# Will this change to a Trainium2 kernel pass its check?

The kernel runs 4 model parts in a row (falcon, t5enc, olmo, t5dec) on the 8 cores of one Trainium2 chip. It is written with Tile and Bass and kept as a source tree under src/, which a build step joins into one file. The check builds it, runs it in the instruction-level simulator with the race detector on, and compares the outputs with a reference. The source before the change passes.

## The change

~~~diff
--- a/src/common/planner.py
+++ b/src/common/planner.py
@@ -116,8 +116,8 @@
             prev = self.op(f"{name}.{step}", ways, [prev or after, *deps], prio, opens=opens)
             first = first or prev
         return first, prev
-    def load(self, name, mbytes, loads, deps=(), prio=0, pace=None, lag=2.3, parts=False, after=None):
-        how = lambda: dict(after=after()) if after else {}
+    def load(self, name, mbytes, loads, deps=(), prio=0, pace=None, lag=2.3, parts=False, after=None, depth=None):
+        how = lambda: {**(dict(after=after()) if after else {}), **(dict(depth=depth) if depth else {})}
         emit = lambda: (self.stream.load_parts if parts else self.stream.load)(loads, **how())
         return self.op(name, {"sp": (load_us(mbytes), emit)}, deps, prio, lag=lag, pace=pace)
     def send(self, name, emit, deps, prio, lag):
--- a/src/common/stream.py
+++ b/src/common/stream.py
@@ -1,3 +1,5 @@
+from collections import Counter, deque
+from concourse import mybir
 from src.common.config import P
 from src.common.order import behind, see
 class Load:
@@ -13,24 +15,27 @@
     return vector.rearrange("(o c) -> o c", o=1)
 def on_all(vector):
     return vector.unsqueeze(0).broadcast_to((P, *vector.shape))
-def _one_run(src):
-    *outer, (step, size) = [tuple(dim) for dim in src.ap][1:]
-    for outer_step, outer_size in reversed(outer):
-        if outer_step != step * size:
-            return False
-        size *= outer_size
-    return True
+def pieces(out, src):
+    size = P * mybir.dt.size(out.dtype)
+    for n in out.shape[1:]:
+        size *= n
+    if out.shape[0] < P or size < 3 << 17:
+        return size, [(out, src)]
+    n = 2 if size < 3 << 18 else 4
+    starts = {2: (0, 64), 4: (0, 64, 32, 96)}[n]
+    return size // n, [(out[at : at + P // n], src[at : at + P // n]) for at in starts]
 class Stream:
-    RING, SIDE, DESC = 16, 4, 1024
+    RING, SIDE = 16, 4
+    FLIGHT = 1 << 20
     def __init__(self, tc):
         self.tc, self.nc = tc, tc.nc
         sems = lambda name, count: [tc.alloc_semaphore(f"{name}{n}") for n in range(count)]
         self.ring, self.side = sems("ring", self.RING), sems("side", self.SIDE)
         self.turn = {id(self.ring): 0, id(self.side): 0}
-    def load(self, loads, *, depth=RING, desc=DESC, gate=(), after=None):
+    def load(self, loads, *, depth=RING, flight=FLIGHT, gate=(), after=None):
         if gate:
             see(self.nc.sync, gate)
-        section = self._section(loads, self.nc.sync, self.ring, depth, desc)
+        section = self._section(loads, self.nc.sync, self.ring, depth, flight)
         if after is not None:
             behind(self.tc, section, after, "leave the DMA engines to what comes first")
         return section
@@ -40,26 +45,30 @@
             last = self.nc.sync.dma_start(out=out, in_=src)
         return last
     def aside(self, loads, queue):
-        return self._section(loads, queue, self.side, self.SIDE, self.DESC)
+        return self._section(loads, queue, self.side, self.SIDE, self.FLIGHT)
     def soft(self, out, in_):
         return self.nc.gpsimd.dma_start(out=out, in_=in_)
-    def _section(self, loads, queue, ring, depth, desc):
+    def _section(self, loads, queue, ring, depth, flight):
         first = self.turn[id(ring)]
         self.turn[id(ring)] = (first + len(loads)) % depth
-        turns = [(ring[(first + n) % depth], one) for n, one in enumerate(loads)]
-        ends = [one.ends() for one in loads]
-        count, done = {}, {}
-        for sem, one in turns:
-            count[sem.name] = count.get(sem.name, 0) + 16
+        sems = [ring[(first + n) % depth] for n in range(len(loads))]
+        work = [pieces(*one.ends()) for one in loads]
+        count, done = Counter(), {}
+        for sem, one, (_, parts) in zip(sems, loads, work):
+            count[sem.name] += 16 * len(parts)
             done[sem, count[sem.name]] = [one.tile]
         count.clear()
+        flying = deque()
         with self.tc.tile_critical(done=done, name="stream"):
             section = self.tc.active_crit_inst
-            for n, ((sem, _), (out, src)) in enumerate(zip(turns, ends)):
-                if count.get(sem.name):
+            for sem, (size, parts) in zip(sems, work):
+                if count[sem.name]:
                     queue.wait_ge(sem, count[sem.name])
-                how = dict(max_dma_last_dim=desc) if _one_run(src) else {}
-                queue.dma_start(out=out, in_=src, **how).then_inc(sem, 16)
-                count[sem.name] = count.get(sem.name, 0) + 16
+                for out, src in parts:
+                    while flying and sum(one[0] for one in flying) + size > flight:
+                        queue.wait_ge(*flying.popleft()[1:])
+                    queue.dma_start(out=out, in_=src).then_inc(sem, 16)
+                    count[sem.name] += 16
+                    flying.append((size, sem, count[sem.name]))
         return section
 
--- a/src/falcon/mlp.py
+++ b/src/falcon/mlp.py
@@ -8,7 +8,8 @@
 from src.falcon.start import column
 def _plan_parts(k, key, shape, src, name, deps, prio, pace):
     loads = k.filled_parts(f"{name}_", 4, shape, lambda part: lambda: by_blocks(src(part)), key)
-    ops = [k.load(f"{name}.{part}", 0.5, [one], deps, prio=prio, pace=pace) for part, one in enumerate(loads)]
+    how = dict(prio=prio, pace=pace, depth=2)
+    ops = [k.load(f"{name}.{part}", 0.5, [one], deps, **how) for part, one in enumerate(loads)]
     return [one.tile for one in loads], ops
 def plan_load_w_up(k, q, deps, prio, pace=None):
     def rows(i):
--- a/src/olmo/config.py
+++ b/src/olmo/config.py
@@ -10,7 +10,6 @@
 SM_SCALE = 0.088388348
 YC = CW // 2
 YW = YC + 2
-LOAD_DEPTH = 4
 def input_shard_spec():
     cols = (None, ALL8)
     return {
--- a/src/olmo/plan.py
+++ b/src/olmo/plan.py
@@ -1,7 +1,7 @@
 from src.common.arena import X_AT, Plan
 from src.common.config import CW, D, KB, KD, P, block
 from src.common.stream import Load, by_blocks, one_row
-from src.olmo.config import E, F, LOAD_DEPTH
+from src.olmo.config import E, F
 SBUF = dict(
     xT=0,
     w_q0=32, w_q1=36, w_k0=40, w_k1=44, w_v0=48, w_v1=52, ang4=56, comb=57,
@@ -40,7 +40,7 @@
         for h in range(2):
             loads.append(s.filled(f"{m}{h}", [P, 8, CW], src[h]))
             s.w |= {(m, 8 * h + k): loads[-1].tile[:, k, :] for k in range(8)}
-    s.stream.load(loads, depth=LOAD_DEPTH)
+    s.stream.load(loads)
 def wo_load(s):
     wo = s.filled("wo", [P, KD, CW], s.ins["w_o"].rearrange("(h e) n -> e h n", e=E))
     s.wo = wo.tile
@@ -56,11 +56,9 @@
             for r in range(lo, hi):
                 s.wgu[j, r], s.wgu_tile[j, r] = t[:, r - lo, :, :], t
     return loads
-def down_loads(s):
+def down_loads(s, qs):
     src = by_blocks(s.ins["w_down"])
-    loads = [s.filled(f"wd{q}", [P, 2, D], src[:, block(q, 2), :]) for q in range(4)]
-    s.wd = [one.tile for one in loads]
+    loads = [s.filled(f"wd{q}", [P, 2, D], src[:, block(q, 2), :]) for q in qs]
+    s.wd += [one.tile for one in loads]
     return loads
-def load_behind(s, gate, loads):
-    s.stream.load(loads, depth=LOAD_DEPTH, gate=[gate])
 
--- a/src/olmo/stages.py
+++ b/src/olmo/stages.py
@@ -10,7 +10,7 @@
 from src.olmo.ffn import down, down_late_last, finish_hidden, gate_up, gate_up_open
 from src.olmo.final import add_partials, fold, norm_and_add, rows_to_all, rows_to_rank0, square_rows
 from src.olmo.oproj import o_project, own_rows, own_sums, x_part, y_norm, y_part
-from src.olmo.plan import down_loads, first_loads, gate_up_loads, load_behind, plan, wo_load
+from src.olmo.plan import down_loads, first_loads, gate_up_loads, plan, wo_load
 from src.olmo.qkv import project, rope_tables, rotate, send_statistics, sum_squares, transpose_x
 from src.olmo.spreads import gain_rows, make_constants, make_late_constants, spread_angles, spread_gains
 class Decoder(Layer):
@@ -29,7 +29,7 @@
     s.v = [s.tile(f"v{i}", [P, CW]) for i in range(NT)]
     s.sm = [s.tile(f"sm{i}", [P, 8], F32) for i in range(NT)]
     s.sc, s.pr, s.pn, s.pts, s.x2ps, s.yn, s.gu, s.fs, s.gu_fresh = {}, {}, {}, {}, {}, {}, {}, {}, set()
-    s.wgu, s.wgu_tile = {}, {}
+    s.wgu, s.wgu_tile, s.wd = {}, {}, []
     s.qr = [s.tile(f"qr{i}", [P, CW], F32) for i in range(NT)]
     s.kr = [s.tile(f"kr{i}", [P, CW], F32) for i in range(NT)]
 def open_block(s):
@@ -53,6 +53,7 @@
     transpose_x(s, 1)
     v = s.vps = [s.bank("v", [P, CW], n=i) for i in range(NT)]
     load()
+    s.stream.load(wo_load(s))
     project(s, q[0], "w_q", 0, range(8, KD))
     sum_squares(s, q[0], 0, 0)
     for i in range(NT):
@@ -82,7 +83,7 @@
     act, dve = s.nc.scalar.copy, s.nc.vector.tensor_copy
     fill("statistics")
     qk_scales(s)
-    load_behind(s, s.ssq_all[:], wo_load(s) + gate_up_loads(s, (0, 1)))
+    s.stream.load(gate_up_loads(s, (0, 1)), gate=[s.ssq_all[:]])
     kh = [scale_keys(s, i, s.kr[i]) for i in range(NT)]
     qh = [scale_queries(s, i, s.qr[i]) for i in range(NT)]
     open_scores(s, 0)
@@ -118,7 +119,7 @@
     mt = mix_heads(s, 1)
     send_mix(s, 1, mt)
     make_late_constants(s)
-def output_projection(s, fill):
+def output_projection(s, fill, stores):
     s.ys = []
     fill("attended")
     x_part(s, 0)
@@ -130,7 +131,9 @@
             s.keep_warm(3, 6)
     fill("y")
     x_part(s, 1)
-    load_behind(s, s.y_all[0][:], gate_up_loads(s, (1, 2, 3, 4, 5, 6, 8)) + down_loads(s))
+    s.stream.load(gate_up_loads(s, (1, 2, 3, 4, 5, 6, 8)) + down_loads(s, range(2)), gate=[s.y_all[0][:]])
+    stores()
+    s.stream.load(down_loads(s, range(2, 4)))
     s.plan.leave(0)
     open_sum = s.x2ps[1, 0][:].rearrange("p a b -> p (a b)")
     keep_warm(s.nc, 1, open_sum, s.const.zeros, start=False, stop=False, skip_group_check=True)
--- a/src/schedule.py
+++ b/src/schedule.py
@@ -14,9 +14,8 @@
     ("olmo", olmo.early),
     ("t5enc", t5enc.rows),
     ("olmo", olmo.queries_keys_values, ("t5dec", t5dec.early_weight)),
-    ("t5enc", t5enc.stores),
     ("olmo", olmo.attention, ("t5dec", t5dec.fill)),
-    ("olmo", olmo.output_projection, ("t5dec", t5dec.fill)),
+    ("olmo", olmo.output_projection, ("t5dec", t5dec.fill), ("t5enc", t5enc.stores)),
     ("t5dec", t5dec.early),
     ("olmo", olmo.hidden),
     ("olmo", olmo.down_and_rows, ("t5dec", t5dec.fill), ("t5dec", t5dec.share)),
--- a/src/t5dec/config.py
+++ b/src/t5dec/config.py
@@ -18,9 +18,9 @@
         "w_gate": cols, "w_up": cols, "w_down": cols, "mem": ("hbm", None), "g_c": (ALL8,), "g_m": (ALL8,),
     }
 UNITS_EARLY = {
-    "statistics": "T0 T1 T2", "attended": "T3", "mix": "K0 *2", "y": "K1", "norm": "v0", "rows": "w0 K2",
+    "statistics": "T0 T1 T2", "attended": "T3", "mix": "K0 *2", "y": "K1", "norm": "", "rows": "K2 K3",
 }
-UNITS_B = "K3 X0 V1 V2 G0 V3 K4"
+UNITS_B = "V0 X0 V1 V2 G0 V3 K4"
 UNITS_C = ("K5", "K6 K7 V4 V5")
 UNITS_X = ("v6 w6", "v7 w7", "", "")
 WARM_K, WARM_S, WARM_V = 1, 5, 2
--- a/src/t5dec/plan.py
+++ b/src/t5dec/plan.py
@@ -33,9 +33,10 @@
 def source_loads(st):
     return [one for n in range(4) for one in mem(st, n)]
 def first_loads(st):
-    return square(st, "wcv") + row(st, "g_a", D) + square(st, "wq") + square(st, "wk") + square(st, "wv")
+    return row(st, "g_a", D) + square(st, "wq") + square(st, "wk") + square(st, "wv")
 def next_loads(st):
-    return row(st, "g_c", CW) + row(st, "g_m", CW) + square(st, "wo") + square(st, "wcq") + ffn(st, 0)
+    gains = row(st, "g_c", CW) + row(st, "g_m", CW)
+    return square(st, "wcv") + gains + square(st, "wo") + square(st, "wcq") + ffn(st, 0)
 def ffn(st, n):
     slots = lambda src: by_rows(st.ins[src])[:, 4 * n : 4 * n + 4, :]
     return [st.filled(f"{name}{n}", [P, 4, FL], slots(src)) for name, src in (("wg", "w_gate"), ("wu", "w_up"))]
--- a/src/t5dec/stages.py
+++ b/src/t5dec/stages.py
@@ -32,16 +32,13 @@
 def fill(st, wait):
     if wait == "mix":
         st.tile("kT", [P, 2, S])
-    if wait == "norm":
-        st.tile("v", [P, RT, CW])
     units(st, UNITS_EARLY[wait], wait if wait in UNIT_BANKS else "tail")
 def early(st):
     st.stream.load(first_loads(st))
 def share(st):
     share_tiles(st, range(OWN_TILES))
 def early_rest(st):
-    theirs = [st.t[f"memT{n}"][:] for n in range(OWN_TILES, RT)]
-    st.stream.load(next_loads(st), gate=theirs)
+    st.stream.load(next_loads(st), gate=st.prog.next_x.rows)
 def open_block(st):
     names = ("mix1_all", "u1_all", "u2_all")
     st.mix1_all, st.u1_all, st.u2_all = (st.tile(name, [P, KD, T]) for name in names)
@@ -58,6 +55,7 @@
 def self_attention(st):
     [st.x] = st.prog.next_x.rows
     own_columns(st.nc.gpsimd, st.tile("xs", [P, CW])[:], st.x, st.prog.pid(st.nc.gpsimd))
+    st.tile("v", [P, RT, CW])
     gains(st, "g_a", [P, KD], "o (p k) -> o k p")
     ssq = x_squares(st)
     x_transposed(st)
~~~

## Review

The diff rewrites Stream._section to split loads into pieces under a bytes-in-flight limit, drops the 4-deep OLMo ring, moves t5enc.stores into the output projection, and reorders T5 decoder units. First question: what does the present src/common/stream.py say about Load.ends, the ring turn, gates and the done map?

~~~text
$ cat -n src/common/stream.py | sed -n '1,70p'
1	from src.common.config import P
2	from src.common.order import behind, see
3	class Load:
4	    def __init__(self, tile, src, out=None):
5	        self.tile, self.src, self.out = tile, src, tile[:] if out is None else out
6	    def ends(self):
7	        return self.out, self.src() if callable(self.src) else self.src
8	def by_rows(matrix):
9	    return matrix.rearrange("(p k) c -> p k c", p=P)
10	def by_blocks(matrix):
11	    return matrix.rearrange("(k p) c -> p k c", p=P)
12	def one_row(vector):
13	    return vector.rearrange("(o c) -> o c", o=1)
14	def on_all(vector):
15	    return vector.unsqueeze(0).broadcast_to((P, *vector.shape))
16	def _one_run(src):
17	    *outer, (step, size) = [tuple(dim) for dim in src.ap][1:]
18	    for outer_step, outer_size in reversed(outer):
19	        if outer_step != step * size:
20	            return False
21	        size *= outer_size
22	    return True
23	class Stream:
24	    RING, SIDE, DESC = 16, 4, 1024
25	    def __init__(self, tc):
26	        self.tc, self.nc = tc, tc.nc
27	        sems = lambda name, count: [tc.alloc_semaphore(f"{name}{n}") for n in range(count)]
28	        self.ring, self.side = sems("ring", self.RING), sems("side", self.SIDE)
29	        self.turn = {id(self.ring): 0, id(self.side): 0}
30	    def load(self, loads, *, depth=RING, desc=DESC, gate=(), after=None):
31	        if gate:
32	            see(self.nc.sync, gate)
33	        section = self._section(loads, self.nc.sync, self.ring, depth, desc)
34	        if after is not None:
35	            behind(self.tc, section, after, "leave the DMA engines to what comes first")
36	        return section
37	    def load_parts(self, loads):
38	        for one in loads:
39	            out, src = one.ends()
40	            last = self.nc.sync.dma_start(out=out, in_=src)
41	        return last
42	    def aside(self, loads, queue):
43	        return self._section(loads, queue, self.side, self.SIDE, self.DESC)
44	    def soft(self, out, in_):
45	        return self.nc.gpsimd.dma_start(out=out, in_=in_)
46	    def _section(self, loads, queue, ring, depth, desc):
47	        first = self.turn[id(ring)]
48	        self.turn[id(ring)] = (first + len(loads)) % depth
49	        turns = [(ring[(first + n) % depth], one) for n, one in enumerate(loads)]
50	        ends = [one.ends() for one in loads]
51	        count, done = {}, {}
52	        for sem, one in turns:
53	            count[sem.name] = count.get(sem.name, 0) + 16
54	            done[sem, count[sem.name]] = [one.tile]
55	        count.clear()
56	        with self.tc.tile_critical(done=done, name="stream"):
57	            section = self.tc.active_crit_inst
58	            for n, ((sem, _), (out, src)) in enumerate(zip(turns, ends)):
59	                if count.get(sem.name):
60	                    queue.wait_ge(sem, count[sem.name])
61	                how = dict(max_dma_last_dim=desc) if _one_run(src) else {}
62	                queue.dma_start(out=out, in_=src, **how).then_inc(sem, 16)
63	                count[sem.name] = count.get(sem.name, 0) + 16
64	        return section
~~~

stream.py lines 51 to 63 show one outstanding DMA per ring semaphore within a section: count restarts at each section and line 60 waits before a semaphore is reused. The change puts up to four pieces on one semaphore and waits on intermediate counts. Where do lib/concourse and its stubs define tile_critical, its done map, and the race checks on semaphore waits?

~~~text
$ grep -rnE 'def tile_critical|semaphore race|SemaphoreRace|ambiguous|done=|done:|intermediate|partial incr|other increments|different increments' lib/concourse
(library or docs, not printed)
~~~

The grep pointed to lib/concourse/tile_rust.pyi line 849 for tile_critical with its done parameter and to lib/concourse/race_detector.pyi line 42 for the SemaphoreRace class. What does tile_rust.pyi say around line 849 on what done means, when its semaphores are cleared, and how two sections on one semaphore are ordered?

~~~text
$ cat -n lib/concourse/tile_rust.pyi | sed -n '846,924p'
(library or docs, not printed)
~~~

The stub at lines 849 to 855 gives the signature alone, so what done means and when semaphores are cleared was not shown. What do the pages in docs say on tile_critical, its done map, and on waits that partial increments of several DMAs can meet?

~~~text
$ grep -rnE 'done=|SemaphoreRace|semaphore race|tile_critical|wait_ge.*(DMA|dma|16)|(each|one|by 1) .*(of the )?16 .*(queue|engine|ring|increment)' docs
(library or docs, not printed)
~~~

The grep pointed to docs/trainium-docs/programming-models/02-tile.md lines 118 to 160: done values count from the entry of the section, and sections may share a semaphore. What do those lines require of shared semaphores?

~~~text
$ cat -n docs/trainium-docs/programming-models/02-tile.md | sed -n '116,172p'
(library or docs, not printed)
~~~

02-tile.md lines 147 to 169 say that values of done count from section entry, that a core's own increment on a listed semaphore waits for the complete count of the previous section, and that order among a body's own instructions is left to the kernel, with waits and drains. So on a shared, listed ring semaphore SP's increments of one section come after the full count of the section before. Do the docs state when the race detector refuses a wait below the sum of outstanding DMA increments on one semaphore?

~~~text
$ grep -rnE '[Rr]ace detect|detect_race|in flight.*(semaphore|wait_ge)|same semaphore|one semaphore|per-engine increment|(partial|out.of.order).*(increment|complet)|then_inc\(sem, 16\)' docs/trainium-docs
(library or docs, not printed)
~~~

The grep pointed to docs/trainium-docs/engines/05-dma-engines.md line 152: with two DMAs in flight on one semaphore, a wait for the first one's count can pass before that DMA has fully landed. The line did not show whether the detector refuses it. What does race_detector.pyi say on ambiguous counts?

~~~text
$ grep -rnE '.{12,}' lib/concourse/race_detector.pyi
(library or docs, not printed)
~~~

race_detector.pyi lines 41 to 49 name SemaphoreRace as a class but do not state its rule. The DMA page lines 145 to 156 describe then_inc(sem, 16) and two DMAs in flight on one semaphore. Does that passage say that the detector reports a wait on a partial count?

~~~text
$ cat -n docs/trainium-docs/engines/05-dma-engines.md | sed -n '127,160p'
(library or docs, not printed)
~~~

05-dma-engines.md lines 147 to 152 show that a count of 16 can mix increments of two DMAs in flight on one semaphore. Open hazards: that wait in _section; SP order of wo, gate-up and the first two down loads ahead of t5enc.stores; v and wcv placement. How do library comments describe the detector's rule for such waits?

~~~text
$ grep -rnE 'SemaphoreRace|([Ss]emaphore|wait_ge|wait value|increments?|in flight).*[Rr]ace detector|[Rr]ace detector.*([Ss]em|wait|increment|in flight|FIFO|queue)' lib/concourse
(library or docs, not printed)
~~~

The comment found at integration.py line 438 is about signals on a group barrier's semaphores, and the lines found state no rule for partial DMA counts; that hazard stays open. Next is SP order: at what offsets do wo, the gate-up tiles, the down tiles and xT lie in src/olmo/plan.py?

~~~text
$ cat -n src/olmo/plan.py | sed -n '1,66p'
1	from src.common.arena import X_AT, Plan
2	from src.common.config import CW, D, KB, KD, P, block
3	from src.common.stream import Load, by_blocks, one_row
4	from src.olmo.config import E, F, LOAD_DEPTH
5	SBUF = dict(
6	    xT=0,
7	    w_q0=32, w_q1=36, w_k0=40, w_k1=44, w_v0=48, w_v1=52, ang4=56, comb=57,
8	    prob0=32, prob1=33, qh0=35, kh0=35.5, qh1=36, kh1=36.5, wo=56,
9	    x2T=32, hT=40, part=44, yn0=44, yn1=48, late=56,
10	    w_gate=64, w_up=96,
11	    **{f"{name}{i}": 88 + 4 * i + n for i in range(2) for n, name in enumerate(("ca_q", "sa_q", "ca_k", "sa_k"))},
12	    rot_a=120, rot_b=121, qr0=122, qr1=123, kr0=124, kr1=125,
13	    mix_all1=132, part_all0=136,
14	    wd0=0, wd1=140, wd2=148, wd3=156,
15	)
16	LANDING = dict(y_all0=4160, y_all1=4160, y_own0=544, y_own1=544, ssq_all=512, part_all1=4 * KB)
17	BANKS = dict(
18	    xt=(4, 5, 6, 7), q=(0, 2), k=(1, 3), v=(4, 5), ang=3, gb=(1, 2), gm=7, st=6,
19	    tot=6, keys=(0, 4), queries=(1, 7), sc=((2, 3), (6, 0)), pt=((4, 1), (4, 5)), mx=((2, 3), (6, 7)),
20	    x2=((0, 1, 2, 3), (4, 5, 6, 7)), y=(4, 5), gu=range(8),
21	    dn=(((0,), (1,), (2,), (3,)), ((5,), (6,), (7, 2), (5, 3))),
22	    oss=(6, 0), ft=(7, 2), fo=(5, 1),
23	)
24	def plan():
25	    fixed, at = {name: int(at * KB) for name, at in SBUF.items()}, 180 * KB
26	    fixed["mix_all0"] = X_AT["t5dec"]
27	    for name, size in LANDING.items():
28	        fixed[name], at = at, at + size
29	    return Plan(fixed, [(16 * KB, 20 * KB), (at, 204 * KB + 896), (20 * KB, 31 * KB)], BANKS)
30	def first_loads(s):
31	    ins = s.ins
32	    s.grow, s.gm8, s.ang4 = s.tile("grow", [1, 3, CW]), s.tile("gm8", [8, CW]), s.tile("ang4", [64, 2, 4, 64])
33	    loads = [Load(s.grow, one_row(ins[m]), s.grow[:, j, :]) for j, m in enumerate(("g_qn", "g_kn", "g_a2"))]
34	    loads.append(Load(s.gm8, ins["g_m2"].rearrange("(b c) -> b c", b=8)))
35	    angles = lambda m: ins[m].rearrange("(a b) e -> a b e", b=4)
36	    loads += [Load(s.ang4, angles(m), s.ang4[:, j, :, :]) for j, m in enumerate(("cos", "sin"))]
37	    s.w = {}
38	    for m in ("w_q", "w_k", "w_v"):
39	        src = ins[m].rearrange("(h p k) n -> h p k n", p=P, k=8)
40	        for h in range(2):
41	            loads.append(s.filled(f"{m}{h}", [P, 8, CW], src[h]))
42	            s.w |= {(m, 8 * h + k): loads[-1].tile[:, k, :] for k in range(8)}
43	    s.stream.load(loads, depth=LOAD_DEPTH)
44	def wo_load(s):
45	    wo = s.filled("wo", [P, KD, CW], s.ins["w_o"].rearrange("(h e) n -> e h n", e=E))
46	    s.wo = wo.tile
47	    return [wo]
48	def gate_up_loads(s, cuts):
49	    loads = []
50	    views = [s.ins[m].rearrange("(r p i) n -> p r i n", p=P, i=2) for m in ("w_gate", "w_up")]
51	    for lo, hi in zip(cuts, cuts[1:]):
52	        for j, key in enumerate(("w_gate", "w_up")):
53	            name, src = f"w{'gu'[j]}{lo}", views[j][:, lo:hi, :, :]
54	            loads.append(s.filled(name, [P, hi - lo, 2, F], src, key=key, plus=lo * 4 * F))
55	            t = loads[-1].tile
56	            for r in range(lo, hi):
57	                s.wgu[j, r], s.wgu_tile[j, r] = t[:, r - lo, :, :], t
58	    return loads
59	def down_loads(s):
60	    src = by_blocks(s.ins["w_down"])
61	    loads = [s.filled(f"wd{q}", [P, 2, D], src[:, block(q, 2), :]) for q in range(4)]
62	    s.wd = [one.tile for one in loads]
63	    return loads
64	def load_behind(s, gate, loads):
65	    s.stream.load(loads, depth=LOAD_DEPTH, gate=[gate])
~~~

plan.py line 8 puts wo at 56 KB, line 7 puts ang4 at 56 KB and comb at 57 KB, so wo starts on ang4; other layers' tiles there were not shown. The change traces wo_load earlier, without the ssq_all gate. In src/olmo/stages.py, which calls lie between load() and the present load_behind?

~~~text
$ cat -n src/olmo/stages.py | sed -n '26,92p'
26	    s.xT = s.tile("xT", [P, KD, T])
27	    s.stat, s.rsc = s.tile("stat", [P, 4], F32), s.tile("rsc", [P, 4], F32)
28	    s.qT, s.kT = s.tile("qT", [P, H, T]), s.tile("kT", [P, H, T])
29	    s.v = [s.tile(f"v{i}", [P, CW]) for i in range(NT)]
30	    s.sm = [s.tile(f"sm{i}", [P, 8], F32) for i in range(NT)]
31	    s.sc, s.pr, s.pn, s.pts, s.x2ps, s.yn, s.gu, s.fs, s.gu_fresh = {}, {}, {}, {}, {}, {}, {}, {}, set()
32	    s.wgu, s.wgu_tile = {}, {}
33	    s.qr = [s.tile(f"qr{i}", [P, CW], F32) for i in range(NT)]
34	    s.kr = [s.tile(f"kr{i}", [P, CW], F32) for i in range(NT)]
35	def open_block(s):
36	    s.ex.settle_all()
37	    s.mix_all = [s.tile(f"mix_all{i}", [P, N_CORES, H, P]) for i in range(NT)]
38	    s.y_all = [s.tile(f"y_all{i}", [P, N_CORES, YW], F32) for i in range(NT)]
39	    s.y_own = [s.tile(f"y_own{i}", [P, YW], F32) for i in range(NT)]
40	    s.part_all0 = s.tile("part_all0", [P, N_CORES, CW])
41	    s.part_all1 = [s.tile(f"part_all1_{n}", [P, 512], key="part_all1", plus=n * KB) for n in range(4)]
42	    s.ex.open(16, [*s.mix_all, *s.y_all, *s.y_own, s.part_all0, *s.part_all1])
43	def queries_keys_values(s, load):
44	    start(s)
45	    s.ssq_all = s.tile("ssq_all", [4 * N_CORES, P], F32)
46	    s.ex.land(s.ssq_all)
47	    transpose_x(s, 0)
48	    q = [s.bank("q", [P, CW], n=0)]
49	    project(s, q[0], "w_q", 0, range(0, 8))
50	    spread_angles(s)
51	    spread_gains(s)
52	    gain_rows(s)
53	    transpose_x(s, 1)
54	    v = s.vps = [s.bank("v", [P, CW], n=i) for i in range(NT)]
55	    load()
56	    project(s, q[0], "w_q", 0, range(8, KD))
57	    sum_squares(s, q[0], 0, 0)
58	    for i in range(NT):
59	        rope_tables(s, i, "q", s.gq)
60	        rope_tables(s, i, "k", s.gk)
61	    rotate(s, q[0], "q", 0, s.qr[0])
62	    q.append(s.bank("q", [P, CW], n=1))
63	    project(s, q[1], "w_q", 1)
64	    sum_squares(s, q[1], 1, 0)
65	    rotate(s, q[1], "q", 1, s.qr[1])
66	    k = [s.bank("k", [P, CW], n=i) for i in range(NT)]
67	    project(s, k[0], "w_k", 0)
68	    sum_squares(s, k[0], 0, 1)
69	    rotate(s, k[0], "k", 0, s.kr[0])
70	    project(s, k[1], "w_k", 1)
71	    sum_squares(s, k[1], 1, 1)
72	    rotate(s, k[1], "k", 1, s.kr[1])
73	    project(s, v[0], "w_v", 0, range(0, 4))
74	    send_statistics(s)
75	    open_block(s)
76	    project(s, v[0], "w_v", 0, range(4, KD))
77	    s.nc.scalar.copy(s.v[0][:], v[0][:])
78	def send_mix(s, i, mt):
79	    flat = lambda t, dims: t[:].rearrange(f"p {dims}h t -> p {dims}(h t)")
80	    s.ex.exchange(f"mix{i}", flat(s.mix_all[i], "r "), flat(mt, ""), BY_SENDER)
81	def attention(s, fill):
82	    act, dve = s.nc.scalar.copy, s.nc.vector.tensor_copy
83	    fill("statistics")
84	    qk_scales(s)
85	    load_behind(s, s.ssq_all[:], wo_load(s) + gate_up_loads(s, (0, 1)))
86	    kh = [scale_keys(s, i, s.kr[i]) for i in range(NT)]
87	    qh = [scale_queries(s, i, s.qr[i]) for i in range(NT)]
88	    open_scores(s, 0)
89	    project(s, s.vps[1], "w_v", 1, range(0, 5))
90	    for i in range(NT):
91	        heads_T(s, "keys", kh[i], s.kT, i, dve)
92	        heads_T(s, "queries", qh[i], s.qT, i, act)
~~~

stages.py lines 50 to 59 place spread_angles before load() and rope_tables after it; those lines did not show who reads ang4 or comb. Which lines of src name ang4, comb, the stores and their source tiles, wcv, or the address of v, to judge wo, the moved stores and the T5 decoder placements?

~~~text
$ grep -rnE 'store|ang4|\bcomb\b|wcv|\bv=[0-9("]|\bout[0-9a-z_]*=[0-9]' src
src/schedule.py:17:    ("t5enc", t5enc.stores),
src/common/handover.py:20:def _store(tc, pairs):
src/common/handover.py:23:def store_rows(tc, pairs):
src/common/handover.py:24:    on_rank0(tc, ENG.SP, lambda: _store(tc, pairs))
src/common/handover.py:25:def to_rank0(ex, sets, pieces, *, own=True, lanes=reach, wait=True, group=None, stores=None):
src/common/handover.py:37:            if stores:
src/common/handover.py:38:                _store(ex.tc, stores(ranks))
src/common/handover.py:39:    ex.send(plan, group, then, (ENG.Pool, ENG.SP) if stores else (ENG.Pool,))
src/t5dec/stages.py:134:    def stores(ranks):
src/t5dec/stages.py:138:    to_rank0(st.ex, sets, [piece(h) for h in range(2)], stores=stores)
src/t5dec/plan.py:8:    "wq": 64, "wk": 72, "wv": 80, "wcq": 88, "wcv": 104, "wo": 112, "wco": 120,
src/t5dec/plan.py:36:    return square(st, "wcv") + row(st, "g_a", D) + square(st, "wq") + square(st, "wk") + square(st, "wv")
src/t5dec/memory.py:38:    st.sum(ps[:], ((mem_slot(st, j, k), st.t["wcv"][:, k, :]) for k in slots), start=0 in parts, stop=1 in parts)
src/olmo/final.py:2:from src.common.handover import NextX, store_rows, to_rank0, tokens_to_all
src/olmo/final.py:31:    store_rows(s.tc, [(s.prog.outs[2][0:P, :], x[:])])
src/olmo/final.py:34:    def stores(ranks):
src/olmo/final.py:39:    to_rank0(s.ex, sets, [(slots[:, 0, :], lambda rank: slots[:, rank, :])], own=False, stores=stores)
src/olmo/plan.py:7:    w_q0=32, w_q1=36, w_k0=40, w_k1=44, w_v0=48, w_v1=52, ang4=56, comb=57,
src/olmo/plan.py:18:    xt=(4, 5, 6, 7), q=(0, 2), k=(1, 3), v=(4, 5), ang=3, gb=(1, 2), gm=7, st=6,
src/olmo/plan.py:32:    s.grow, s.gm8, s.ang4 = s.tile("grow", [1, 3, CW]), s.tile("gm8", [8, CW]), s.tile("ang4", [64, 2, 4, 64])
src/olmo/plan.py:36:    loads += [Load(s.ang4, angles(m), s.ang4[:, j, :, :]) for j, m in enumerate(("cos", "sin"))]
src/olmo/spreads.py:6:    s.comb = s.tile("comb", [64, 260])
src/olmo/spreads.py:7:    zero_one(s.nc, s.comb[:], [([[-1, 260]], 3, 4)])
src/olmo/spreads.py:24:        pairs = ((s.comb[:, off(b) : off(b) + P], s.ang4[:, :, b, :]) for b in range(4))
src/falcon/down.py:2:from src.common.handover import columns_to_all, store_rows, to_rank0
src/falcon/down.py:66:    _plan_store(k, s, slice(0, DC), a)
src/falcon/down.py:67:def _plan_store(k, s, cut, arrived):
src/falcon/down.py:72:    emit = k.scoped(f"store{s}", lambda: store_rows(k.tc, pairs))
src/falcon/down.py:73:    k.op(f"store{s}.{cut.start}", {"sp": (0.5, emit)}, [arrived], 60)
src/falcon/down.py:79:    _plan_store(k, s, cut, k.send(f"gather{s}.{lo}", send, [ready], 5, 4.0))
src/falcon/plan.py:11:    x=92, xn=100, h=108, w_qkv=124, v=148, ka=153, qa=161, pt=169, mix=181, junk=182,
src/t5enc/stages.py:10:from src.t5enc.ffn import down, ffn_unit, ffn_up, send_hid, send_out, store_out
src/t5enc/stages.py:63:def stores(e):
src/t5enc/stages.py:65:        store_out(e, i)
src/t5enc/stages.py:167:    return {"F": up, "G": unit, "D": dn, "W": lambda i: store_out(e, i)}
src/t5enc/ffn.py:4:from src.common.handover import columns_to_all, own_tokens, store_rows, to_rank0
src/t5enc/ffn.py:75:def store_out(e, i):
src/t5enc/ffn.py:78:    store_rows(e.tc, [(e.prog.outs[1][i * P : (i + 1) * P, :].rearrange("p (r c) -> p r c", r=8), e.rows[i][:])])
~~~

The grep showed ang4 and comb together at src/olmo/spreads.py line 24, wcv at t5dec/plan.py line 8 and t5dec/memory.py line 38, and the stores reading e.rows at t5enc/ffn.py line 78; it did not show where e.rows or v lies. Those stay open. The partial-count wait weighs most. What does the check report on the changed kernel?

## Verdict

1. The change splits a load of 384 KB or more over at least P partitions into two or four pieces in Stream._section, all on one ring semaphore. Within a section it caps flight at 1 MB by waiting for the oldest piece. It moves wo_load, t5enc.stores and the wcv load, puts one V0 in UNITS_B for the T5 decoder's v0 and w0, and moves K3 to rows.
2. Before, stream.py lines 58 to 63 waited for the full count before reusing a semaphore within a section, so one DMA was in flight per semaphore there. Across sections, by 02-tile.md line 157, a core's own increment on a semaphore listed in done waits for the previous section's count; that closes falcon's depth=2 reuse.
3. Now a later piece can wait for 16 on a semaphore while another piece of the same load is in flight there. 05-dma-engines.md lines 147 to 152 say that the engines of a DMA finish independently and each adds its own increment, so increments of both pieces can meet 16. The done values use the total and stay sound.
4. wo at 56 KB starts on ang4 (olmo/plan.py lines 7 and 8). spreads.py line 24 reads ang4 and comb, likely inside spread_angles, which stages.py line 50 traces before the new wo load. This is likely safe.
5. The stores read e.rows (t5enc/ffn.py line 78). Its address, and that of the T5 decoder's v, were not read, so overwrite or deadlock there stays open.
6. The detector's rule for partial counts was not found in print. The risk in step 3 weighs most and likely comes out as a semaphore race.

Forecast: semaphore race.

## The check

~~~text
tile_stack_falcon_t5_olmo_t5dec_b.py: 50 modules, 3273 lines
E   concourse.bass_interp.WorkerRaceCondition: Worker process crashed during simulation: 5 (exit code 1), 6 (exit code 1), 7 (exit code 1), 8 (exit code 1)
E   Worker 5 raised bass_rust.SemaphoreRace: SP (I-14056) waits for semaphore $111 ring10 >= 32, which can be met by SP (I-14051) (incremented it to 32) and also by SP (I-14054) (incremented it to 80): on hardware the wait may pass after either.
E   (The other workers' errors are in this exception's `raised`, and on stderr.)
1 failed
~~~

## Finding the cause

The check raised SemaphoreRace: I-14056 waits for ring10 at 32, while I-14051 took it to 32 and I-14054 to 80. The address of e.rows and that of v remain unread. What do the lines of check.log say about these instructions and the source lines that issued them?

~~~text
$ grep -rnE 'I-140[45][0-9]|ring10|SemaphoreRace|stream\.py|stages\.py|plan\.py|mlp\.py|qkv\.py' check.log
33:bass_rust.SemaphoreRace: SP (I-14056) waits for semaphore $111 ring10 >= 32, which can be met by SP (I-14051) (incremented it to 32) and also by SP (I-14054) (incremented it to 80): on hardware the wait may pass after either.
47:bass_rust.SemaphoreRace: SP (I-14056) waits for semaphore $111 ring10 >= 32, which can be met by SP (I-14051) (incremented it to 32) and also by SP (I-14054) (incremented it to 80): on hardware the wait may pass after either.
61:bass_rust.SemaphoreRace: SP (I-14056) waits for semaphore $111 ring10 >= 32, which can be met by SP (I-14051) (incremented it to 32) and also by SP (I-14054) (incremented it to 80): on hardware the wait may pass after either.
75:bass_rust.SemaphoreRace: SP (I-14056) waits for semaphore $111 ring10 >= 32, which can be met by SP (I-14051) (incremented it to 32) and also by SP (I-14054) (incremented it to 80): on hardware the wait may pass after either.
90:E   Worker 5 raised bass_rust.SemaphoreRace: SP (I-14056) waits for semaphore $111 ring10 >= 32, which can be met by SP (I-14051) (incremented it to 32) and also by SP (I-14054) (incremented it to 80): on hardware the wait may pass after either.
~~~

The same message names counts 32 and 80 on ring10, which differ by three further increments of 16. Which lines of src now call the Stream section, pass depth or flight, or allocate through the ring, so that a per-piece semaphore change covers each caller?

~~~text
$ grep -rnE 'stream\.|\.aside\(|depth=|flight|_section|pieces\(|RING|SIDE' src
src/common/gated.py:1:def gated_section(
src/common/stream.py:18:def pieces(out, src):
src/common/stream.py:28:    RING, SIDE = 16, 4
src/common/stream.py:33:        self.ring, self.side = sems("ring", self.RING), sems("side", self.SIDE)
src/common/stream.py:35:    def load(self, loads, *, depth=RING, flight=FLIGHT, gate=(), after=None):
src/common/stream.py:38:        section = self._section(loads, self.nc.sync, self.ring, depth, flight)
src/common/stream.py:48:        return self._section(loads, queue, self.side, self.SIDE, self.FLIGHT)
src/common/stream.py:51:    def _section(self, loads, queue, ring, depth, flight):
src/common/stream.py:55:        work = [pieces(*one.ends()) for one in loads]
src/common/stream.py:68:                    while flying and sum(one[0] for one in flying) + size > flight:
src/common/planner.py:119:    def load(self, name, mbytes, loads, deps=(), prio=0, pace=None, lag=2.3, parts=False, after=None, depth=None):
src/common/planner.py:120:        how = lambda: {**(dict(after=after()) if after else {}), **(dict(depth=depth) if depth else {})}
src/common/planner.py:121:        emit = lambda: (self.stream.load_parts if parts else self.stream.load)(loads, **how())
src/t5dec/stages.py:29:    st.stream.load(source_loads(st), gate=gate)
src/t5dec/stages.py:31:    st.stream.load(square(st, "wck"))
src/t5dec/stages.py:37:    st.stream.load(first_loads(st))
src/t5dec/stages.py:41:    st.stream.load(next_loads(st), gate=st.prog.next_x.rows)
src/t5dec/stages.py:75:    st.stream.load(ffn(st, 1), gate=[st.mix1_all[:]])
src/t5dec/stages.py:91:    st.stream.load(rest, gate=[st.u1_all[:], st.rows1[:]])
src/t5dec/stages.py:101:    st.stream.load(w_down(st, DOWN_BEHIND), after=st.copied)
src/olmo/stages.py:56:    s.stream.load(wo_load(s))
src/olmo/stages.py:86:    s.stream.load(gate_up_loads(s, (0, 1)), gate=[s.ssq_all[:]])
src/olmo/stages.py:134:    s.stream.load(gate_up_loads(s, (1, 2, 3, 4, 5, 6, 8)) + down_loads(s, range(2)), gate=[s.y_all[0][:]])
src/olmo/stages.py:136:    s.stream.load(down_loads(s, range(2, 4)))
src/olmo/plan.py:43:    s.stream.load(loads)
src/olmo/ffn.py:2:from src.common.gated import gated_section
src/olmo/ffn.py:29:    gated_section(s.relay, "hidden", done, FT, 2, products, silu, multiply, hold_gpsimd=1)
src/falcon/start.py:59:            k.stream.soft(raw[at : at + n, :], k.ins[name][:].rearrange("(n p) -> n p", p=P))
src/falcon/start.py:98:            k.stream.soft(k.ka[64:67, pair, 0, :], const[:, :])
src/falcon/start.py:99:            k.stream.soft(k.ka[0:3, pair, 1, :], const[:, :])
src/falcon/start.py:124:    load = lambda: k.stream.soft(slope[:], on_all(k.ins["slope"][:]))
src/falcon/mlp.py:11:    how = dict(prio=prio, pace=pace, depth=2)
src/falcon/ln1.py:88:            k.stream.aside([early], nc.scalar)
src/t5enc/stages.py:13:    RINGS, attention_tiles, early_tiles, ffn_tiles, plan, plan_first_loads, rest_loads, start_tiles,
src/t5enc/stages.py:39:    e.ring = e.banks(RINGS["start"])
src/t5enc/stages.py:49:    e.ring = e.banks(RINGS["attention"])
src/t5enc/stages.py:56:    e.ring = e.banks(RINGS["hand_over"])
src/t5enc/stages.py:58:    e.ring = e.banks(RINGS["ffn"])
src/t5enc/plan.py:24:RINGS = dict(start=(3, 4, 5, 6, 7, 0, 1, 2), attention=(3,), hand_over=(4, 5, 6, 7, 3), ffn=range(8))
src/t5enc/plan.py:63:        e.stream.load([*loads, Load(e.g_m, ins["g_m"][:].rearrange("(m p) -> p m", p=P))])
(43 lines in all)
~~~

The five lines found in check.log, from 33 to 90, repeat the one message and name no source line; the grep over src listed Stream.load callers in t5dec, olmo, t5enc and planner.py, and aside in falcon/ln1.py, though cut at 40 of 43 lines. What do the changed lines of src/common/stream.py show about piece order, waits and counts?

~~~text
$ cat -n src/common/stream.py | sed -n '16,75p'
16	def on_all(vector):
17	    return vector.unsqueeze(0).broadcast_to((P, *vector.shape))
18	def pieces(out, src):
19	    size = P * mybir.dt.size(out.dtype)
20	    for n in out.shape[1:]:
21	        size *= n
22	    if out.shape[0] < P or size < 3 << 17:
23	        return size, [(out, src)]
24	    n = 2 if size < 3 << 18 else 4
25	    starts = {2: (0, 64), 4: (0, 64, 32, 96)}[n]
26	    return size // n, [(out[at : at + P // n], src[at : at + P // n]) for at in starts]
27	class Stream:
28	    RING, SIDE = 16, 4
29	    FLIGHT = 1 << 20
30	    def __init__(self, tc):
31	        self.tc, self.nc = tc, tc.nc
32	        sems = lambda name, count: [tc.alloc_semaphore(f"{name}{n}") for n in range(count)]
33	        self.ring, self.side = sems("ring", self.RING), sems("side", self.SIDE)
34	        self.turn = {id(self.ring): 0, id(self.side): 0}
35	    def load(self, loads, *, depth=RING, flight=FLIGHT, gate=(), after=None):
36	        if gate:
37	            see(self.nc.sync, gate)
38	        section = self._section(loads, self.nc.sync, self.ring, depth, flight)
39	        if after is not None:
40	            behind(self.tc, section, after, "leave the DMA engines to what comes first")
41	        return section
42	    def load_parts(self, loads):
43	        for one in loads:
44	            out, src = one.ends()
45	            last = self.nc.sync.dma_start(out=out, in_=src)
46	        return last
47	    def aside(self, loads, queue):
48	        return self._section(loads, queue, self.side, self.SIDE, self.FLIGHT)
49	    def soft(self, out, in_):
50	        return self.nc.gpsimd.dma_start(out=out, in_=in_)
51	    def _section(self, loads, queue, ring, depth, flight):
52	        first = self.turn[id(ring)]
53	        self.turn[id(ring)] = (first + len(loads)) % depth
54	        sems = [ring[(first + n) % depth] for n in range(len(loads))]
55	        work = [pieces(*one.ends()) for one in loads]
56	        count, done = Counter(), {}
57	        for sem, one, (_, parts) in zip(sems, loads, work):
58	            count[sem.name] += 16 * len(parts)
59	            done[sem, count[sem.name]] = [one.tile]
60	        count.clear()
61	        flying = deque()
62	        with self.tc.tile_critical(done=done, name="stream"):
63	            section = self.tc.active_crit_inst
64	            for sem, (size, parts) in zip(sems, work):
65	                if count[sem.name]:
66	                    queue.wait_ge(sem, count[sem.name])
67	                for out, src in parts:
68	                    while flying and sum(one[0] for one in flying) + size > flight:
69	                        queue.wait_ge(*flying.popleft()[1:])
70	                    queue.dma_start(out=out, in_=src).then_inc(sem, 16)
71	                    count[sem.name] += 16
72	                    flying.append((size, sem, count[sem.name]))
73	        return section
~~~

stream.py line 54 takes one semaphore per load and lines 67 to 72 put each piece on it, so line 69 waits for a partial count. Giving each piece its own semaphore changes what depth=2 means in src/falcon/mlp.py. Which tile shapes do the loads there use, and how many pieces would each have?

~~~text
$ cat -n src/falcon/mlp.py | sed -n '1,45p'
1	from concourse import bass
2	from src.common.config import ACTF, KB, KD, P, block
3	from src.common.pe import project_T
4	from src.common.planner import Later, mm_us
5	from src.common.routes import xor_index
6	from src.common.stream import by_blocks
7	from src.falcon.config import DC, KF
8	from src.falcon.start import column
9	def _plan_parts(k, key, shape, src, name, deps, prio, pace):
10	    loads = k.filled_parts(f"{name}_", 4, shape, lambda part: lambda: by_blocks(src(part)), key)
11	    how = dict(prio=prio, pace=pace, depth=2)
12	    ops = [k.load(f"{name}.{part}", 0.5, [one], deps, **how) for part, one in enumerate(loads)]
13	    return [one.tile for one in loads], ops
14	def plan_load_w_up(k, q, deps, prio, pace=None):
15	    def rows(i):
16	        row = xor_index(k.prog.pid(k.nc.sync) % 4, i) * DC
17	        return k.ins["w_up"][bass.ds(row, DC), q * 512 : (q + 1) * 512]
18	    k.w_up[q], k.ready_up[q] = _plan_parts(k, f"w_up{q}", [P, 4, 512], rows, f"w_up{q}", deps, prio, pace)
19	def plan_load_w_down(k, i, deps, prio, pace=None):
20	    def columns(part):
21	        column = xor_index(k.prog.pid(k.nc.sync) % 4, i) * DC
22	        return k.ins["w_down"][part * 4 * P : (part + 1) * 4 * P, bass.ds(column, DC)]
23	    key = ("w_up1", "w_down1", "w_down2", "w_up0")[i]
24	    k.w_down[i], k.ready_down[i] = _plan_parts(k, key, [P, 4, DC], columns, f"w_down{i}", deps, prio, pace)
25	def plan_up(k, s, arrived, after):
26	    nc, tag = k.nc, f"up{s}"
27	    over = {} if s == 0 else dict(key="h2", plus=(s - 1) * 4 * KB)
28	    hid = k.tile(f"hid{s}", [P, KF, P], **over)
29	    k.hid[s], k.hid_ready[s], k.up_read[s] = hid, [], []
30	    for q in range(4):
31	        acc, steps = Later(lambda: k.tagged("acc", (P, 4, P), name="up")), []
32	        for f in range(4):
33	            def pe(q=q, f=f, acc=acc):
34	                weight = lambda d, f: k.w_up[q][d // 4][:, d % 4, block(f)]
35	                project_T(nc, lambda f: acc.opened()[:, f, :], weight, lambda d: k.h2[s][:, d // 4, d % 4, :], [f])
36	            steps.append((f"{q}.{f}", mm_us(P, KD), pe, [*arrived, *k.ready_up[q]]))
37	        first, prev = k.chain(tag, tag, "acc", steps, 40 + s)
38	        k.up_read[s].append(prev)
39	        def act(q=q, acc=acc):
40	            for f in range(4):
41	                last = nc.scalar.activation(
42	                    hid[:, 4 * q + f, :], acc[:, f, :], ACTF.Gelu_apprx_tanh, bias=column(k, "b_up", 4 * q + f)
43	                )
44	            return last
45	        deps = [prev, k.ready_vec["b_up"], *after]
~~~

mlp.py lines 18 and 20 to 24 show [P, 4, 512] and [P, 4, DC] tiles; the size of DC was not printed, and the 0.5 MB of line 12 likely gives two pieces under stream.py lines 22 to 24. Does a ring semaphore for each piece, with depth 4 in mlp.py, let the check pass?

The message names SP instruction I-14056, which waits for ring10 at 32, and two increments that can meet it: I-14051 brings ring10 to 32 and I-14054 brings it to 80. In src/common/stream.py line 54 takes one semaphore for each load, and lines 67 to 72 start all pieces of that load on it. A four-piece load from a count of 16 gives 32, 48, 64 and 80. Line 69 then waits for the first piece at 32 while the later pieces are in flight, and their engine increments can fill that count. The split into pieces together with the flight wait on a partial count set it off. A turn of the ring for each piece is tried next, and depth in src/falcon/mlp.py then counts pieces.

~~~diff
--- a/src/common/stream.py
+++ b/src/common/stream.py
@@ -50,25 +50,26 @@
         return self.nc.gpsimd.dma_start(out=out, in_=in_)
     def _section(self, loads, queue, ring, depth, flight):
         first = self.turn[id(ring)]
-        self.turn[id(ring)] = (first + len(loads)) % depth
-        sems = [ring[(first + n) % depth] for n in range(len(loads))]
-        work = [pieces(*one.ends()) for one in loads]
+        split = [(one.tile, *pieces(*one.ends())) for one in loads]
+        work = [(tile, size, *ends) for tile, size, parts in split for ends in parts]
+        self.turn[id(ring)] = (first + len(work)) % depth
+        sems = [ring[(first + n) % depth] for n in range(len(work))]
         count, done = Counter(), {}
-        for sem, one, (_, parts) in zip(sems, loads, work):
-            count[sem.name] += 16 * len(parts)
-            done[sem, count[sem.name]] = [one.tile]
+        for sem, (tile, *_) in zip(sems, work):
+            count[sem.name] += 16
+            done[sem, count[sem.name]] = [tile]
         count.clear()
         flying = deque()
         with self.tc.tile_critical(done=done, name="stream"):
             section = self.tc.active_crit_inst
-            for sem, (size, parts) in zip(sems, work):
+            for sem, (_, size, out, src) in zip(sems, work):
                 if count[sem.name]:
                     queue.wait_ge(sem, count[sem.name])
-                for out, src in parts:
-                    while flying and sum(one[0] for one in flying) + size > flight:
-                        queue.wait_ge(*flying.popleft()[1:])
-                    queue.dma_start(out=out, in_=src).then_inc(sem, 16)
-                    count[sem.name] += 16
-                    flying.append((size, sem, count[sem.name]))
+                    flying = deque(one for one in flying if one[1] is not sem)
+                while flying and sum(one[0] for one in flying) + size > flight:
+                    queue.wait_ge(*flying.popleft()[1:])
+                queue.dma_start(out=out, in_=src).then_inc(sem, 16)
+                count[sem.name] += 16
+                flying.append((size, sem, count[sem.name]))
         return section
 
--- a/src/falcon/mlp.py
+++ b/src/falcon/mlp.py
@@ -8,7 +8,7 @@
 from src.falcon.start import column
 def _plan_parts(k, key, shape, src, name, deps, prio, pace):
     loads = k.filled_parts(f"{name}_", 4, shape, lambda part: lambda: by_blocks(src(part)), key)
-    how = dict(prio=prio, pace=pace, depth=2)
+    how = dict(prio=prio, pace=pace, depth=4)
     ops = [k.load(f"{name}.{part}", 0.5, [one], deps, **how) for part, one in enumerate(loads)]
     return [one.tile for one in loads], ops
 def plan_load_w_up(k, q, deps, prio, pace=None):
~~~

The semaphore race on ring10 should be gone, since a semaphore has one piece in flight within a section and each flight wait names that piece's full count. The check likely passes; the moved t5enc.stores and the placement of v and wcv remain unproven and could show a second fault.

~~~text
tile_stack_falcon_t5_olmo_t5dec_b.py: 50 modules, 3274 lines
Relative error of output 0 in the simulator: 4.741e-03
Relative error of output 1 in the simulator: 6.352e-03
Relative error of output 2 in the simulator: 7.200e-03
Relative error of output 3 in the simulator: 8.164e-03
1 passed
~~~

The fix was run again with one part left out at a time (lines of the changed kernel):
- src/common/stream.py:53: needed; without it: E   ValueError: not enough values to unpack (expected 4, got 2)
- src/common/stream.py:57: needed; without it: E   ValueError: too many values to unpack (expected 2)
- src/common/stream.py:64: needed; without it: E   ValueError: too many values to unpack (expected 2)
- src/common/stream.py:67: needed; without it: E   NameError: name 'parts' is not defined
- src/falcon/mlp.py:11: not needed, the check passes without it.

What is left of the fix, which passes:

~~~diff
--- a/src/common/stream.py
+++ b/src/common/stream.py
@@ -50,25 +50,26 @@
         return self.nc.gpsimd.dma_start(out=out, in_=in_)
     def _section(self, loads, queue, ring, depth, flight):
         first = self.turn[id(ring)]
-        self.turn[id(ring)] = (first + len(loads)) % depth
-        sems = [ring[(first + n) % depth] for n in range(len(loads))]
-        work = [pieces(*one.ends()) for one in loads]
+        split = [(one.tile, *pieces(*one.ends())) for one in loads]
+        work = [(tile, size, *ends) for tile, size, parts in split for ends in parts]
+        self.turn[id(ring)] = (first + len(work)) % depth
+        sems = [ring[(first + n) % depth] for n in range(len(work))]
         count, done = Counter(), {}
-        for sem, one, (_, parts) in zip(sems, loads, work):
-            count[sem.name] += 16 * len(parts)
-            done[sem, count[sem.name]] = [one.tile]
+        for sem, (tile, *_) in zip(sems, work):
+            count[sem.name] += 16
+            done[sem, count[sem.name]] = [tile]
         count.clear()
         flying = deque()
         with self.tc.tile_critical(done=done, name="stream"):
             section = self.tc.active_crit_inst
-            for sem, (size, parts) in zip(sems, work):
+            for sem, (_, size, out, src) in zip(sems, work):
                 if count[sem.name]:
                     queue.wait_ge(sem, count[sem.name])
-                for out, src in parts:
-                    while flying and sum(one[0] for one in flying) + size > flight:
-                        queue.wait_ge(*flying.popleft()[1:])
-                    queue.dma_start(out=out, in_=src).then_inc(sem, 16)
-                    count[sem.name] += 16
-                    flying.append((size, sem, count[sem.name]))
+                    flying = deque(one for one in flying if one[1] is not sem)
+                while flying and sum(one[0] for one in flying) + size > flight:
+                    queue.wait_ge(*flying.popleft()[1:])
+                queue.dma_start(out=out, in_=src).then_inc(sem, 16)
+                count[sem.name] += 16
+                flying.append((size, sem, count[sem.name]))
         return section
 
~~~

## Why

In the changed src/common/stream.py, Stream._section put all pieces of a load on one ring semaphore, and its flight wait named the count after one piece. The check reported SemaphoreRace: SP's wait for ring10 >= 32 could be met by I-14051, which took it to 32, and by I-14054, which took it to 80. With a turn of the ring for each piece, the check passed; the depth edit in src/falcon/mlp.py was not needed. Leaving out single parts of the stream.py patch gave only Python errors, so the runs do not separate the new turns from the line that filters flying. In these runs, a flight wait on one piece's count with later pieces in flight on that semaphore failed, while waiting for the earlier count before each further DMA on a semaphore within a section held.

Read before the verdict: src/common/stream.py:1-70, lib/concourse/tile_rust.pyi:846-924, docs/trainium-docs/programming-models/02-tile.md:116-172, docs/trainium-docs/engines/05-dma-engines.md:127-160, src/olmo/plan.py:1-66, src/olmo/stages.py:26-92.
